# Will this change to a Trainium2 kernel pass its check?

The kernel runs 3 model parts in a row (tinystar, lstm, stablelm) on the 8 cores of one Trainium2 chip. It is written with Tile and Bass and kept as a source tree under src/, which a build step joins into one file. The check builds it, runs it in the instruction-level simulator with the race detector on, and compares the outputs with a reference. The source before the change passes.

## The change

~~~diff
--- a/src/duet.py
+++ b/src/duet.py
@@ -65,27 +65,28 @@
             steps.run(lanes, arena, c, ls, n, self.exchange, self.turn(5), pieces, sends)
             if n == 3:
                 norm.power(lanes, c, sl, self.exchange.cc.last_trigger)
-        with Section(lanes, "last_rows") as s:
+        with Section(lanes, "queries") as s:
             s.act.mark(lanes.nc.scalar.activation(c.spark[:], c.minus_half[:], Act.Exp))
             s.done(s.act, c.spark, c.minus_half)
+            self.stream.pump(s, len(self.stream.loads) - self.stream.sent)
             heads.spread(s, self.arena, self.c, self.sl)
-            self.stream.pump(s, len(self.stream.loads) - self.stream.sent)
-            self.project(3)(s)
+        self.decode()
         outputs.rows(self.exchange, ls, 3)
         outputs.store_tokens()
         outputs.store_rows()
-        self.decode()
         for half in range(2):
             self.exchange.gather(sl.mixall[half][:].rearrange("p r u b -> p r (u b)"), sl.mixt[half][:].rearrange("p u b -> p (u b)"))
         for half in range(2):
             output.run(lanes, arena, c, sl, half)
-        self.exchange.gather(sl.y2all[:], sl.y2[:])
+            rows = slice(half * 64, half * 64 + 64)
+            self.exchange.gather(sl.y2all[rows], sl.y2[rows])
     def decode(self):
         with Section(self.lanes, "decode") as s:
             d = attend.Decode(s, self.arena, self.c, self.sl)
             d.prepare()
             for g in range(4):
                 d.scores(g)
+            self.project(3)(s)
             for g in range(4):
                 d.rows(g)
                 d.top(g)
--- a/src/schedule.py
+++ b/src/schedule.py
@@ -14,7 +14,7 @@
 from src.tinystar import layers as tinystar
 from src.tinystar import load as tinystar_load
 from src.tinystar.plan import Plan as TinystarPlan
-SENDS = 2 + STEPS + STEPS + 1 + 1 + STEPS // 2 + 2 + 1
+SENDS = 2 + STEPS + STEPS + 1 + 1 + STEPS // 2 + 2 + 2
 def all_loads(ins, c, ts, ls, sl):
     first, second = tinystar_load.loads(ins, ts, 0), tinystar_load.loads(ins, ts, 1)
     halves = stablelm_load.cache(sl.keys, ins["stablelm_k_past"], 2)
@@ -49,5 +49,7 @@
                 stablelm_load.columns(s, arena, c, sl, 4)
         tinystar.run(lanes, arena, c, ts, stream, exchange, ins, between, before_last, keys)
         Duet(lanes, arena, c, ls, sl, keys, stream, exchange).run(ts.x, outputs)
-    nc.sync.dma_start(out=outs[2][:, :], in_=sl.y2all[:].rearrange("b r n -> b (r n)"))
+    for half in range(2):
+        rows = slice(half * 64, half * 64 + 64)
+        nc.sync.dma_start(out=outs[2][rows, :], in_=sl.y2all[rows].rearrange("b r n -> b (r n)"))
 
--- a/src/stablelm/plan.py
+++ b/src/stablelm/plan.py
@@ -36,7 +36,9 @@
         self.turned = late.take("sl_turned", [P, GROUPS, P], F32)
         self.back = late.take("sl_back", [P, GROUPS, P], BF16)
         self.weights = late.take("sl_weights", [P, GROUPS, P], BF16)
-        self.px = [late.take(f"sl_px{g}", [P, 2, 8, PER], BF16) for g in range(GROUPS)]
+        self.px = [late.take(f"sl_px{g}", [P, 2, 8, PER], BF16) for g in range(GROUPS - 1)]
+        self.px.append(arena.region("act", skip=43904).take("sl_px3", [P, 2, 8, PER], BF16))
+        late.take("sl_gap", [P, 2, 8, PER], BF16)
         self.y2all = late.take("sl_y2all", [P, 8, OWN], BF16)
         self.ht = arena.region("act", skip=26112).take("sl_ht", [P, KT, P], BF16)
         late = arena.region("act", skip=26112)
~~~

## Review

The diff moves sl_px3 in src/stablelm/plan.py to the region "act" with skip 43904 and leaves a gap tile in its old place. Which tiles does this file place in "act" from skip 26112 on, and what sizes do they have?

~~~text
$ cat -n src/stablelm/plan.py | sed -n '1,75p'
1	from src.common.types import BF16, F32, P
2	from src.stablelm.config import BATCH, CHUNK, GROUPS, HALF, HEADS, KT, OWN, PER, ROT, RUN
3	KB = 1024
4	VALUES = (("ring", 18 * KB), ("ring", 27 * KB), ("ring", 36 * KB), ("ring", 45 * KB), ("raw", 0), ("ring", 0), ("ring", 54 * KB), ("raw", 8 * KB))
5	class Plan:
6	    def __init__(self, arena):
7	        const = arena.region("const", skip=14 * KB + 512)
8	        self.rows = const.take("sl_rows", [2 * KT, P], BF16)
9	        self.vec = const.take("sl_vec", [P, 2 * KT], F32)
10	        self.bias = const.take("sl_bias", [1, 3 * OWN], BF16)
11	        self.cs16 = const.take("sl_cs16", [P, 4, ROT], BF16)
12	        self.cs = const.take("sl_cs", [P, 4, ROT], F32)
13	        self.stack = const.take("sl_stack", [P, OWN // HEADS], BF16)
14	        self.place = const.take("sl_place", [P, PER], F32)
15	        self.quarter = const.take("sl_quarter", [P, GROUPS], F32)
16	        self.w = [arena.region("ring", skip=skip * KB).take(f"sl_w{n}", [P, KT, OWN], BF16) for n, skip in (("q", 0), ("k", 9), ("v", 54))]
17	        self.w_o = arena.region("ring", skip=9 * KB).take("sl_w_o", [P, KT, OWN], BF16)
18	        keys = arena.region("keys")
19	        self.keys = [keys.take(f"sl_k{i}", [P, CHUNK, RUN], BF16) for i in range(BATCH // CHUNK)]
20	        self.values = [arena.region(name, skip=skip).take(f"sl_v{i}", [P, CHUNK, RUN], BF16) for i, (name, skip) in enumerate(VALUES)]
21	        early = arena.region("act")
22	        self.x = early.take("sl_x", [P, 8, P], BF16)
23	        self.xown = early.take("sl_xown", [P, OWN], BF16)
24	        self.st = early.take("sl_st", [P, 2, 6], F32)
25	        self.mv = early.take("sl_mv", [P, 2], F32)
26	        self.rstd = early.take("sl_rstd", [P, 1], F32)
27	        self.stat = early.take("sl_stat", [P, 8, GROUPS], F32)
28	        early = arena.region("act", skip=3 * KB)
29	        self.qkv = early.take("sl_qkv", [P, 3 * OWN], F32)
30	        self.rot = early.take("sl_rot", [P, 2, 8 * 2 * ROT], F32)
31	        self.qd = early.take("sl_qd", [P, HEADS, P], BF16)
32	        self.qx = early.take("sl_qx", [P, 8, BATCH], BF16)
33	        self.xn = arena.region("act", skip=43904).take("sl_xn", [P, HALF], BF16)
34	        late = arena.region("act", skip=12 * KB)
35	        self.quarters = late.take("sl_quarters", [P, GROUPS, P], F32)
36	        self.turned = late.take("sl_turned", [P, GROUPS, P], F32)
37	        self.back = late.take("sl_back", [P, GROUPS, P], BF16)
38	        self.weights = late.take("sl_weights", [P, GROUPS, P], BF16)
39	        self.px = [late.take(f"sl_px{g}", [P, 2, 8, PER], BF16) for g in range(GROUPS)]
40	        self.y2all = late.take("sl_y2all", [P, 8, OWN], BF16)
41	        self.ht = arena.region("act", skip=26112).take("sl_ht", [P, KT, P], BF16)
42	        late = arena.region("act", skip=26112)
43	        self.m1 = late.take("sl_m1", [P, HEADS, P], BF16)
44	        self.mix32 = late.take("sl_mix32", [P, OWN], F32)
45	        self.mixb = late.take("sl_mixb", [P, OWN], BF16)
46	        self.mixt = [late.take(f"sl_mixt{i}", [P, 2, P // 2], BF16) for i in range(2)]
47	        self.y2 = late.take("sl_y2", [P, OWN], BF16)
48	        self.conv = late.take("sl_conv", [P, 2, P], F32)
49	        self.mixall = [late.take(f"sl_mixall{i}", [P, 8, 2, P // 2], BF16) for i in range(2)]
~~~

Line 33 places sl_xn at "act" skip 43904, the offset where the diff puts sl_px3; lines 41 to 49 start at 26112. The sizes stay symbolic there. What are HALF, PER, OWN, KT and GROUPS, how large is the region "act", and who else takes from it?

~~~text
$ grep -rnE 'region\(|"act"|^(BATCH|CHUNK|GROUPS|HALF|HEADS|KT|OWN|PER|ROT|RUN|P|H|STEPS)\b.*=|skip=43904|class Region|KB\b.*act' src
src/tinystar/config.py:3:KT = D // 128
src/tinystar/config.py:8:HALF = D // 2
src/tinystar/config.py:9:GROUPS, PER = 3, 4
src/tinystar/start.py:29:    gap = arena.region("act", skip=36 * 1024).take("gap", [P, 2 * P], F32)
src/tinystar/plan.py:6:        act = arena.region("act")
src/tinystar/plan.py:10:        act = arena.region("act", skip=12 * 1024)
src/tinystar/plan.py:31:        const = arena.region("const", skip=2048)
src/tinystar/plan.py:33:        late = arena.region("act", skip=43904)
src/tinystar/plan.py:40:        ring = arena.region("ring")
src/common/arena.py:6:    "act": (17 * KB, 47616),
src/common/arena.py:12:class Region:
src/common/arena.py:31:    def region(self, name, skip=0):
src/common/consts.py:7:        region = arena.region("const")
src/common/consts.py:12:        scratch = arena.region("ring")
src/common/types.py:5:P = 128
src/common/types.py:6:GROUPS = [list(range(CORES))]
src/lstm/config.py:1:STEPS, SEQS, HID = 8, 96, 1024
src/lstm/config.py:2:KT = HID // 128
src/lstm/plan.py:5:        early = arena.region("act", skip=3072)
src/lstm/plan.py:7:        act = arena.region("act", skip=12 * 1024)
src/lstm/plan.py:19:        self.y0 = arena.region("act", skip=46080).take("y0", [P, FT * P], BF16)
src/lstm/plan.py:20:        const = arena.region("const", skip=11 * 1024)
src/lstm/plan.py:24:        raw = arena.region("raw")
src/lstm/plan.py:27:        self.h0 = [arena.region("ring", skip=(8 + 9 * i) * 1024).take(f"ls_h0{i}", [SEQS, HID // 2], BF16) for i in range(2)]
src/lstm/plan.py:28:        late = arena.region("ring", skip=62 * 1024)
src/stablelm/config.py:1:BATCH, D, HEADS, E, PAST = 128, 2048, 4, 64, 128
src/stablelm/config.py:2:HALF = D // 2
src/stablelm/config.py:3:KT = D // 128
src/stablelm/config.py:4:OWN = HEADS * E
src/stablelm/config.py:5:RUN = 4 * E
src/stablelm/config.py:6:GROUPS, PER = 4, 32
src/stablelm/config.py:7:CHUNK = 16
src/stablelm/config.py:8:ROT = 8
src/stablelm/plan.py:7:        const = arena.region("const", skip=14 * KB + 512)
src/stablelm/plan.py:16:        self.w = [arena.region("ring", skip=skip * KB).take(f"sl_w{n}", [P, KT, OWN], BF16) for n, skip in (("q", 0), ("k", 9), ("v", 54))]
src/stablelm/plan.py:17:        self.w_o = arena.region("ring", skip=9 * KB).take("sl_w_o", [P, KT, OWN], BF16)
src/stablelm/plan.py:18:        keys = arena.region("keys")
src/stablelm/plan.py:20:        self.values = [arena.region(name, skip=skip).take(f"sl_v{i}", [P, CHUNK, RUN], BF16) for i, (name, skip) in enumerate(VALUES)]
src/stablelm/plan.py:21:        early = arena.region("act")
src/stablelm/plan.py:28:        early = arena.region("act", skip=3 * KB)
(44 lines in all)
~~~

The grep gave HALF 1024, PER 32, OWN 256, KT 16, GROUPS 4, and lines 6 of src/common/arena.py and 7 and 19 of src/lstm/plan.py as further bounds and users of "act". Which LSTM tiles lie over bytes 43904 to 44928, where sl_px3 now goes?

~~~text
$ cat -n src/lstm/plan.py | sed -n '1,40p'
1	from src.common.types import BF16, F32, P
2	from src.lstm.config import FT, HID, KT, PER, SEQS, STEPS
3	class Plan:
4	    def __init__(self, arena):
5	        early = arena.region("act", skip=3072)
6	        self.xt = [early.take(f"ls_xt{n}", [P, 8, FT * PER], BF16) for n in range(STEPS)]
7	        act = arena.region("act", skip=12 * 1024)
8	        self.state = [act.take(f"ls_state{i}", [P, 2, KT, SEQS], BF16) for i in range(4)]
9	        self.h0t = act.take("ls_h0t", [P, KT, SEQS], BF16)
10	        self.xs = [act.take(f"ls_xs{i}", [P, 2, FT, SEQS], BF16) for i in range(4)]
11	        self.xown = act.take("ls_xown", [P, STEPS, SEQS], BF16)
12	        self.send = [act.take(f"ls_send{i}", [P, SEQS], BF16) for i in range(2)]
13	        self.cell = [act.take(f"ls_cell{i}", [P, SEQS], F32) for i in range(2)]
14	        self.gate = act.take("ls_gate", [P, 4, SEQS], F32)
15	        self.prod = act.take("ls_prod", [P, 2, SEQS], F32)
16	        self.xsend = act.take("ls_xsend", [P, STEPS, FT, PER], BF16)
17	        self.yt = act.take("ls_yt", [P, 2, SEQS], BF16)
18	        self.y1 = [act.take(f"ls_y1{i}", [SEQS, 2, P], BF16) for i in range(4)]
19	        self.y0 = arena.region("act", skip=46080).take("y0", [P, FT * P], BF16)
20	        const = arena.region("const", skip=11 * 1024)
21	        self.w_own = const.take("ls_w_own", [P, KT, P], BF16)
22	        self.b_in = const.take("ls_b_in", [1, 4 * P], BF16)
23	        self.b_own = const.take("ls_b_own", [P, 1], F32)
24	        raw = arena.region("raw")
25	        self.w_in = raw.take("ls_w_in", [P, KT, 4 * P], BF16)
26	        self.w_back = raw.take("ls_w_back", [P, KT, 4 * P], BF16)
27	        self.h0 = [arena.region("ring", skip=(8 + 9 * i) * 1024).take(f"ls_h0{i}", [SEQS, HID // 2], BF16) for i in range(2)]
28	        late = arena.region("ring", skip=62 * 1024)
29	        self.c0 = late.take("ls_c0", [SEQS, P], BF16)
30	        self.b_row = late.take("ls_b_row", [1, P], BF16)
31	        self.first = late.take("ls_first", [P, P], BF16)
~~~

The diff keeps project(3), scores, rows and top in the Duet class of src/duet.py, and moves calls between sections. What did run and project do in order before, and which sections carry the stream pump and the LSTM outputs?

~~~text
$ cat -n src/duet.py | sed -n '1,80p'
1	from src.common import norm
2	from src.common.order import Section
3	from src.common.types import Act
4	from src.lstm import cell, project, start, steps
5	from src.stablelm import attend, heads, load, output
6	class Duet:
7	    def __init__(self, lanes, arena, c, ls, sl, keys, stream, exchange):
8	        self.lanes, self.arena, self.c, self.ls, self.sl, self.stream, self.exchange = lanes, arena, c, ls, sl, stream, exchange
9	        self.keys = keys
10	        self.own = [lanes.dma(f"own{i}") for i in range(5)]
11	    def turn(self, n):
12	        return lambda s: self.keys.turn(s, n)
13	    def pump(self, n):
14	        return lambda s: self.stream.pump(s, n)
15	    def drive(self, i, quarters, step=(0, 1)):
16	        return lambda s: cell.drive(s, self.arena, self.c, self.ls, i, quarters, step)
17	    def second_drive(self, s):
18	        s.pe.wait(s.dve, s.dve.n)
19	        self.drive(0, range(4), (1,))(s)
20	    def by_step(self, n):
21	        return lambda s: s.give(("inputs", n // 2), s.dve, cell.by_step(s, s.dve, self.ls, n // 2, n % 2))
22	    def own_inputs(self, i):
23	        def piece(s):
24	            s.sp.wait(s.dve, s.dve.n)
25	            project.own_columns(s, self.c, self.ls, i, self.own[i])
26	        return piece
27	    def project(self, i):
28	        return lambda s: project.pair(s, self.arena, self.c, self.ls, i, 7)
29	    def first_rows(self, s):
30	        project.first_rows(s, self.arena, self.c, self.ls, 6)
31	    def statistics(self, s):
32	        heads.statistics(s, self.sl)
33	        load.own_input(s, self.c, self.sl, self.own[4])
34	    def turned(self, s):
35	        heads.turned(s, self.arena, self.c, self.sl)
36	    def qkv(self, part):
37	        return lambda s: heads.project(s, self.arena, self.c, self.sl, part)
38	    def rotate(self, s):
39	        heads.rotate(s, self.sl)
40	    def pieces(self):
41	        low, high = (0, 1), (2, 3)
42	        return (
43	            (self.pump(2), self.second_drive, self.own_inputs(0), self.by_step(2), self.by_step(3), self.drive(1, low), self.turn(3)),
44	            (self.pump(2), self.own_inputs(1), self.drive(1, high), self.turn(6)),
45	            (self.pump(2), self.project(0), self.first_rows, self.by_step(4), self.by_step(5), self.drive(2, low)),
46	            (self.pump(2), self.own_inputs(2), self.drive(2, high), self.statistics, self.turn(5)),
47	            (self.pump(2), self.by_step(6), self.by_step(7), self.drive(3, low), self.turned),
48	            (self.pump(2), self.own_inputs(3), self.drive(3, high), self.qkv(0), self.turn(3)),
49	            (self.pump(2), self.project(1), self.qkv(1)),
50	            (self.pump(2), self.project(2), self.qkv(2), self.rotate),
51	        )
52	    def sends(self):
53	        ls, sl, gather = self.ls, self.sl, self.exchange.gather
54	        inputs = lambda n: lambda: start.send_inputs(ls, self.exchange, n)
55	        rows = lambda i: lambda: self.outputs.rows(self.exchange, ls, i)
56	        tokens = lambda: self.outputs.tokens(self.exchange, ls)
57	        return ((inputs(4),), (inputs(5),), (lambda: gather(sl.x[:], ls.first[:]), inputs(6)), (inputs(7),), (rows(0),), (), (rows(1),),
58	                (rows(2), tokens))
59	    def run(self, x, outputs):
60	        self.outputs = outputs
61	        lanes, arena, c, ls, sl = self.lanes, self.arena, self.c, self.ls, self.sl
62	        start.turned(lanes, arena, c, ls, x, self.exchange)
63	        start.start_state(lanes, arena, c, ls)
64	        for n, (pieces, sends) in enumerate(zip(self.pieces(), self.sends())):
65	            steps.run(lanes, arena, c, ls, n, self.exchange, self.turn(5), pieces, sends)
66	            if n == 3:
67	                norm.power(lanes, c, sl, self.exchange.cc.last_trigger)
68	        with Section(lanes, "last_rows") as s:
69	            s.act.mark(lanes.nc.scalar.activation(c.spark[:], c.minus_half[:], Act.Exp))
70	            s.done(s.act, c.spark, c.minus_half)
71	            heads.spread(s, self.arena, self.c, self.sl)
72	            self.stream.pump(s, len(self.stream.loads) - self.stream.sent)
73	            self.project(3)(s)
74	        outputs.rows(self.exchange, ls, 3)
75	        outputs.store_tokens()
76	        outputs.store_rows()
77	        self.decode()
78	        for half in range(2):
79	            self.exchange.gather(sl.mixall[half][:].rearrange("p r u b -> p r (u b)"), sl.mixt[half][:].rearrange("p u b -> p (u b)"))
80	        for half in range(2):
~~~

The lines gave sl_px3's old offset as 12288 plus 6144 plus 3072, 21504, where ls_state3 also starts (12288 plus 3 times 3072), so project(3) may read it. The tiles over 43904 still need FT. What does project.pair in src/lstm/project.py, imported at line 4 of src/duet.py, read, write and wait for?

~~~text
$ cat -n src/lstm/project.py | sed -n '1,75p'
1	import concourse.bass as bass
2	from src.common import moves
3	from src.common.types import P, Alu
4	from src.lstm.config import FT, KT, SEQS
5	def own_columns(s, c, p, i, lane):
6	    src = p.xs[i][:, :, bass.ds(c.pid % FT, 1), :].rearrange("p t f b -> p t (f b)")
7	    s.load(lane, p.xown[:, 2 * i:2 * i + 2, :], src, p.xown, p.xs[i])
8	def pair(s, arena, c, p, i, bank):
9	    nc = s.lanes.nc
10	    ps = arena.bank(bank)[:, 0:2 * SEQS]
11	    s.claim(s.pe, bank)
12	    for k in range(KT):
13	        last = nc.tensor.matmul(ps, lhsT=p.w_own[:, k, :], rhs=p.state[i][:, :, k, :], start=k == 0, stop=k == KT - 1)
14	    n = s.pe.mark(last)
15	    s.dve.wait(s.pe, n)
16	    n = s.dve.mark(nc.vector.scalar_tensor_tensor(p.yt[:].rearrange("p t b -> p (t b)"), ps, p.b_own[:, 0:1],
17	                                                  p.xown[:, 2 * i:2 * i + 2, :].rearrange("p t b -> p (t b)"), Alu.add, Alu.add))
18	    s.pe.wait(s.dve, n)
19	    ps = arena.bank16(bank)[0:SEQS, 0:2 * P]
20	    n = moves.turn(s, c, ps, [p.yt[:, t, :] for t in range(2)])
21	    s.give(bank, s.act, moves.copy_after(s, s.act, p.y1[i][:].rearrange("p t u -> p (t u)"), ps, (s.pe, n)))
22	    s.done(s.pe, p.w_own, p.state[i], p.yt, c.ident, arena.pairs[bank // 2])
23	    s.done(s.dve, p.yt, p.b_own, p.xown, arena.pairs[bank // 2])
24	    s.hand(s.act, p.y1[i])
25	    s.done(s.act, arena.pairs[bank // 2])
26	def first_rows(s, arena, c, p, bank):
27	    ps = arena.bank16(bank)[:, 0:P]
28	    s.claim(s.pe, bank)
29	    n = moves.turn(s, c, ps, [p.yt[:].rearrange("p t b -> p (t b)")[:, 0:P]])
30	    s.give(bank, s.dve, moves.copy_after(s, s.dve, p.first[:], ps, (s.pe, n)))
31	    s.done(s.pe, p.yt)
32	    s.hand(s.dve, p.first)
~~~

The listing of src/duet.py showed attend imported at line 5, and the diff's context lines call attend.Decode. Which engine writes each sl_px tile, which PSUM banks do scores use, and which waits guard them before project(3) runs in the middle?

~~~text
$ cat -n src/stablelm/attend.py | sed -n '1,80p'
1	from src.common import moves
2	from src.common.types import P, Act, Alu, Axis
3	from src.stablelm.config import CHUNK, E, GROUPS, HEADS, OWN, PER, SCALE
4	from src.stablelm.heads import regroup
5	class Decode:
6	    def __init__(self, s, arena, c, p):
7	        self.s, self.nc, self.arena, self.c, self.p = s, s.lanes.nc, arena, c, p
8	        self.scored, self.turned, self.weighed, self.spreads, self.mixed, self.taken = ({} for _ in range(6))
9	    def prepare(self):
10	        s, p = self.s, self.p
11	        for px in p.px:
12	            s.dve.mark(self.nc.vector.memset(px[:], 0.0))
13	        s.done(s.dve, *p.px)
14	    def scores(self, g):
15	        s, nc, p = self.s, self.nc, self.p
16	        ps = self.arena.bank(g)
17	        for keys in p.keys[2 * g:2 * g + 2]:
18	            s.claim(s.pe, ("turned", keys.name))
19	        for b in range(g * PER, (g + 1) * PER):
20	            keys = p.keys[b // CHUNK]
21	            for pair in range(2):
22	                at = (2 * (b % PER) + pair) * 8
23	                last = nc.tensor.matmul(ps[:, at:at + 8], lhsT=keys[:, b % CHUNK, pair * P:(pair + 1) * P], rhs=p.qx[:, :, b],
24	                                        start=at == 0, stop=at == 504, skip_group_check=True)
25	        self.scored[g] = s.pe.mark(last)
26	        s.done(s.pe, p.qx, self.arena.pairs[g // 2], *p.keys[2 * g:2 * g + 2])
27	    def rows(self, g):
28	        s, nc, p = self.s, self.nc, self.p
29	        src = self.arena.bank(g).rearrange("p (b r h s) -> p h r s b", r=2, h=HEADS, s=2)
30	        out = p.quarters[:, g, :].rearrange("p (r s b) -> p r s b", r=2, s=2)
31	        for h, lane in enumerate((s.act, s.dve, s.act, s.dve)):
32	            rows = slice(h * PER, (h + 1) * PER)
33	            moves.copy_after(s, lane, out[rows], src[rows, h], (s.pe, self.scored[g]))
34	            s.done(lane, p.quarters, self.arena.pairs[g // 2])
35	        s.dve.wait(s.act, s.act.n)
36	        s.dve.wait_self()
37	        s.dve.mark(nc.vector.transpose(p.turned[:, g, :], p.quarters[:, g, :]))
38	    def top(self, g):
39	        s, nc, p = self.s, self.nc, self.p
40	        base = p.stat[:, 1, g:g + 1]
41	        s.dve.wait_self()
42	        s.dve.mark(nc.vector.reduce_max(base, p.turned[:, g, :], axis=Axis.X))
43	        s.dve.wait_self()
44	        self.turned[g] = s.dve.mark(nc.vector.tensor_scalar(base, base, p.stat[:, 0, g:g + 1], -SCALE, Alu.max, Alu.mult))
45	    def weigh(self, g):
46	        s, nc, p = self.s, self.nc, self.p
47	        col = lambda i: p.stat[:, i, g:g + 1]
48	        s.act.wait(s.dve, self.turned[g])
49	        s.act.mark(nc.scalar.activation(p.weights[:, g, :], p.turned[:, g, :], Act.Exp, bias=col(1), scale=SCALE, accum_out=col(3)))
50	        self.weighed[g] = s.act.mark(nc.scalar.activation(col(2), col(0), Act.Exp, bias=col(1), scale=SCALE))
51	    def spread(self, g):
52	        s, nc, p = self.s, self.nc, self.p
53	        col = lambda i: p.stat[:, i, g:g + 1]
54	        s.dve.wait(s.act, self.weighed[g])
55	        s.dve.mark(nc.vector.tensor_tensor(col(4), col(3), col(2), Alu.add))
56	        s.dve.wait_self()
57	        s.dve.mark(nc.vector.reciprocal(col(4), col(4)))
58	        s.dve.wait_self()
59	        s.dve.mark(nc.vector.tensor_scalar(p.weights[:, g, :], p.weights[:, g, :], col(4), None, Alu.mult))
60	        s.dve.mark(nc.vector.tensor_tensor(col(5), col(2), col(4), Alu.mult))
61	        s.dve.wait_self()
62	        s.dve.mark(nc.vector.transpose(p.back[:, g, :], p.weights[:, g, :]))
63	        s.dve.wait_self()
64	        src = p.back[:, g, :].rearrange("p (r s b) -> p r s b", r=2, s=2)
65	        out = p.px[g][:].rearrange("p r (h s) b -> p h r s b", s=2)
66	        for h in range(HEADS):
67	            lane = s.dve if h == 1 else s.act
68	            rows = slice(h * PER, (h + 1) * PER)
69	            if h == 0:
70	                lane.wait(s.dve, s.dve.n)
71	            self.spreads.setdefault(g, {})[lane] = moves.copy(s, lane, out[rows, h], src[rows])
72	        s.done(s.act, p.turned, p.stat, p.weights, p.back, p.px[g])
73	        s.done(s.dve, p.turned, p.stat, p.weights, p.back, p.px[g])
74	    def mix(self, g):
75	        s, nc, p = self.s, self.nc, self.p
76	        s.claim(s.pe, 4 + g)
77	        for lane, n in self.spreads[g].items():
78	            s.pe.wait(lane, n)
79	        ps = self.arena.bank(4 + g)[:, 0:8 * PER]
80	        for b in range(g * PER, (g + 1) * PER):
~~~

Lines 13 and 22 of src/lstm/project.py show project(3) reads ls_state3, and by lines 11 and 12 of src/stablelm/attend.py prepare, called before it, memsets each sl_px. What does Section do in src/common/order.py, imported at line 2 of src/duet.py?

~~~text
$ cat -n src/common/order.py | sed -n '1,80p'
1	class Lane:
2	    def __init__(self, engine, sem):
3	        self.engine, self.sem, self.n, self.seen = engine, sem, 0, {}
4	    def mark(self, inst, by=1):
5	        inst.then_inc(self.sem, by)
6	        self.n += by
7	        return self.n
8	    def wait(self, other, n):
9	        if n > self.seen.get(other, 0):
10	            self.engine.wait_ge(other.sem, n)
11	            self.seen[other] = n
12	    def wait_self(self):
13	        self.wait(self, self.n)
14	class Lanes:
15	    def __init__(self, tc):
16	        nc = tc.nc
17	        self.tc, self.nc = tc, nc
18	        self.pe = Lane(nc.tensor, tc.alloc_semaphore("lane_pe"))
19	        self.act = Lane(nc.scalar, tc.alloc_semaphore("lane_act"))
20	        self.dve = Lane(nc.vector, tc.alloc_semaphore("lane_dve"))
21	        self.pool = Lane(nc.gpsimd, tc.alloc_semaphore("lane_pool"))
22	        self.sp = Lane(nc.sync, None)
23	        self.dmas = []
24	    def dma(self, name):
25	        lane = Lane(None, self.tc.alloc_semaphore(name))
26	        self.dmas.append(lane)
27	        return lane
28	class Section:
29	    def __init__(self, lanes, name):
30	        self.lanes, self.name, self.keys, self.credits, self.arrivals = lanes, name, {}, {}, {}
31	        self.ends, self.hands = {}, []
32	        self.pe, self.act, self.dve, self.pool, self.sp = lanes.pe, lanes.act, lanes.dve, lanes.pool, lanes.sp
33	    def _all(self):
34	        return [self.pe, self.act, self.dve, self.pool, self.sp, *self.lanes.dmas]
35	    def __enter__(self):
36	        for lane in self._all():
37	            lane.n, lane.seen = 0, {}
38	        self.guard = self.lanes.tc.tile_critical(name=self.name, done=self.keys)
39	        self.guard.__enter__()
40	        return self
41	    def done(self, lane, *tensors):
42	        self.ends.setdefault(lane, {}).update((t.name, t) for t in tensors)
43	    def hand(self, lane, *tensors, skip=0):
44	        self.hands.append((lane, lane.n + skip, tensors))
45	    def give(self, what, lane, n=None):
46	        self.credits.setdefault(what, []).append((lane, lane.n if n is None else n))
47	    def claim(self, lane, *what):
48	        for one in what:
49	            for other, n in self.credits.pop(one, ()):
50	                lane.wait(other, n)
51	    def arrived(self, lane, tensor):
52	        for dma, n in self.arrivals.get(tensor.name, ()):
53	            lane.wait(dma, n)
54	    def load(self, lane, out, in_, *tensors, engine=None, run=None):
55	        cap = {"max_dma_last_dim": run} if run else {}
56	        n = lane.mark((engine or self.lanes.nc.sync).dma_start(out=out, in_=in_, **cap), 16)
57	        if tensors:
58	            self.done(lane, *tensors)
59	        return n
60	    def __exit__(self, *args):
61	        if args[0] is None:
62	            for lane, n, tensors in self.hands:
63	                self.keys.setdefault((lane.sem, min(n, lane.n)), []).extend(t[:] for t in tensors)
64	            for lane in self._all():
65	                if lane.n:
66	                    self.keys.setdefault((lane.sem, lane.n), []).extend(t[:] for t in self.ends.get(lane, {}).values())
67	        return self.guard.__exit__(*args)
~~~

Line 76 of src/stablelm/attend.py has the PE claim bank 4 plus g, and bank 7 is also project(3)'s by line 28 of src/duet.py. What follows in mix, and who gives and claims bank 7 in the rest of this file?

~~~text
$ cat -n src/stablelm/attend.py | sed -n '74,130p'
74	    def mix(self, g):
75	        s, nc, p = self.s, self.nc, self.p
76	        s.claim(s.pe, 4 + g)
77	        for lane, n in self.spreads[g].items():
78	            s.pe.wait(lane, n)
79	        ps = self.arena.bank(4 + g)[:, 0:8 * PER]
80	        for b in range(g * PER, (g + 1) * PER):
81	            values, at = p.values[b // CHUNK], b % PER * 8
82	            s.arrived(s.pe, values)
83	            for pair in range(2):
84	                last = nc.tensor.matmul(ps[:, at:at + 8], lhsT=values[:, b % CHUNK, pair * P:(pair + 1) * P], rhs=p.px[g][:, pair, :, b % PER],
85	                                        start=at == 0 and pair == 0, stop=b % PER == PER - 1 and pair == 1, skip_group_check=True)
86	        self.mixed[g] = s.pe.mark(last)
87	        s.done(s.pe, p.px[g], self.arena.pairs[2 + g // 2], *p.values[2 * g:2 * g + 2])
88	    def take(self, g):
89	        s, p = self.s, self.p
90	        src = self.arena.bank(4 + g)[:, 0:8 * PER].rearrange("p (b h s) -> p s h b", h=HEADS, s=2)
91	        counts = []
92	        for t, lane in enumerate((s.act, s.dve)):
93	            rows = slice(t * E, (t + 1) * E)
94	            counts.append((lane, moves.copy_after(s, lane, p.m1[rows, :, g * PER:(g + 1) * PER], src[rows, t], (s.pe, self.mixed[g]))))
95	            s.done(lane, p.m1, self.arena.pairs[2 + g // 2])
96	        self.taken[g] = counts
97	    def new_weights(self, half):
98	        rows = slice(half * 64, half * 64 + 64)
99	        self.s.dve.wait_self()
100	        self.regrouped = regroup(self.s, self.p, self.arena.bank(2 + half), self.p.stat[:, 5, :], self.p.stat[:, 6, :], half, rows)
101	    def finish(self, half):
102	        s, nc, p = self.s, self.nc, self.p
103	        rows = slice(half * 64, half * 64 + 64)
104	        for lane, n in (*self.taken[2 * half], *self.taken[2 * half + 1]):
105	            s.pe.wait(lane, n)
106	        ps = self.arena.bank(half)[rows, 0:OWN]
107	        for h in range(HEADS):
108	            last = nc.tensor.matmul(ps[:, h * E:(h + 1) * E], lhsT=p.m1[:, h, rows], rhs=p.stack[:], start=h == 0, stop=h == 3, skip_group_check=True)
109	        n = s.pe.mark(last)
110	        heads = lambda t: t.rearrange("p (h e) -> p h e", e=E)
111	        new = heads(p.qkv[rows, 2 * OWN:])
112	        s.dve.wait_self()
113	        s.dve.mark(nc.vector.tensor_tensor(heads(p.mix32[rows, :]), new, p.stat[rows, 6, :].unsqueeze(2).to_broadcast([64, HEADS, E]), Alu.mult))
114	        s.dve.wait_self()
115	        s.dve.wait(s.pe, n)
116	        n = s.dve.mark(nc.vector.tensor_tensor(p.mixb[rows, :], p.mix32[rows, :], ps, Alu.add))
117	        s.pe.wait(s.dve, n)
118	        out = self.arena.bank16(2 + half)[:, 0:P]
119	        n = moves.turn(s, self.c, out, [p.mixb[rows, u * P:(u + 1) * P] for u in range(2)], rows)
120	        moves.copy_after(s, s.dve, p.mixt[half][:].rearrange("p u b -> p (u b)"), out, (s.pe, n))
121	        s.done(s.pe, p.m1, p.stack, p.mixb, self.c.ident, *self.arena.pairs[0:2])
122	        s.hand(s.dve, p.mixt[half])
123	        s.done(s.dve, p.mix32, p.mixb, p.stat, p.qkv, *self.arena.pairs[0:2])
~~~

Section.claim pops credits of its own section only, and bank 7 is given by the ACT copy at line 21 of src/lstm/project.py and claimed at line 76 of src/stablelm/attend.py. The diff also moves outputs.rows, store_tokens and store_rows behind decode and pump before spread. Where are these and gather defined?

~~~text
$ grep -rnE 'def (store_tokens|store_rows|rows|tokens|gather|pump|spread|take|turn)\b|class (Outputs|Stream|Exchange|Sends)|y2all|\.sent\b|SENDS|stream\.loads|arrivals|\bOutputs\(|sl\.y2\b|p\.y2\b' src
src/duet.py:11:    def turn(self, n):
src/duet.py:13:    def pump(self, n):
src/duet.py:72:            self.stream.pump(s, len(self.stream.loads) - self.stream.sent)
src/duet.py:82:        self.exchange.gather(sl.y2all[:], sl.y2[:])
src/outputs.py:4:class Outputs:
src/outputs.py:11:    def tokens(self, exchange, ls):
src/outputs.py:13:    def rows(self, exchange, ls, i):
src/outputs.py:15:    def store_tokens(self):
src/outputs.py:17:    def store_rows(self):
src/tinystar/attend.py:61:    def turn(self, g, j):
src/schedule.py:17:SENDS = 2 + STEPS + STEPS + 1 + 1 + STEPS // 2 + 2 + 1
src/schedule.py:36:    outputs = Outputs(nc, outs)
src/schedule.py:41:    buffers = [*(t[:] for t in (*ts.kvall, *ls.xt, *ls.state, sl.x, *sl.mixall, sl.y2all)), *outputs.buffers()]
src/schedule.py:43:    with Exchange(tc, SENDS, buffers) as exchange:
src/schedule.py:52:    nc.sync.dma_start(out=outs[2][:, :], in_=sl.y2all[:].rearrange("b r n -> b (r n)"))
src/common/norm.py:20:def turn(s, c, bank, ps, tiles, ready):
src/common/moves.py:2:def turn(s, c, out, tiles, rows=slice(0, P)):
src/common/arena.py:15:    def take(self, name, shape, dtype):
src/common/stream.py:23:    def take(self):
src/common/stream.py:26:class Stream:
src/common/stream.py:30:        self.loads, self.sent = [], 0
src/common/stream.py:33:    def pump(self, s, n=1):
src/common/stream.py:34:        for load in self.loads[self.sent:self.sent + n]:
src/common/stream.py:35:            lane = self.rings[self.sent % RING]
src/common/stream.py:41:            s.arrivals.setdefault(load.tensor.name, []).append((lane, lane.n))
src/common/stream.py:42:            self.sent += 1
src/common/order.py:30:        self.lanes, self.name, self.keys, self.credits, self.arrivals = lanes, name, {}, {}, {}
src/common/order.py:52:        for dma, n in self.arrivals.get(tensor.name, ()):
src/common/exchange.py:2:class Exchange:
src/common/exchange.py:13:    def gather(self, every, mine, pattern="R p f -> S p R f", hold=False):
src/stablelm/output.py:15:        s.dve.mark(nc.vector.tensor_tensor(p.y2[rows, :], p.xown[rows, :], ps, Alu.add))
src/stablelm/output.py:20:        s.done(s.dve, p.y2, p.xown, arena.pairs[2])
src/stablelm/plan.py:40:        self.y2all = late.take("sl_y2all", [P, 8, OWN], BF16)
src/stablelm/attend.py:27:    def rows(self, g):
src/stablelm/attend.py:51:    def spread(self, g):
src/stablelm/attend.py:88:    def take(self, g):
src/stablelm/heads.py:69:def spread(s, arena, c, p):
src/stablelm/keys.py:9:    def turn(self, s, n, lanes=None):
~~~

Grep pointed to src/common/exchange.py:13 for gather, src/outputs.py for the outputs and src/schedule.py:41 for the buffers, a list that includes sl.y2all. What orders gather's write of y2all against tiles that share bytes, such as sl_m1 at 26112?

~~~text
$ cat -n src/common/exchange.py | sed -n '1,60p'
1	from src.common.types import GROUPS
2	class Exchange:
3	    def __init__(self, tc, sems, buffers):
4	        self.tc, self.used = tc, 0
5	        self.open = tc.collective(replica_groups=GROUPS, shared_outs=buffers, sems=sems)
6	    def __enter__(self):
7	        self.cc = self.open.__enter__()
8	        return self
9	    def __exit__(self, *args):
10	        if args[0] is None:
11	            assert self.used == len(self.cc.sems), f"{self.used} sends"
12	        return self.open.__exit__(*args)
13	    def gather(self, every, mine, pattern="R p f -> S p R f", hold=False):
14	        sem = self.cc.sems[self.used]
15	        self.used += 1
16	        inc = self.cc.remote_dma_broadcast_einops(every, mine, remote_sem=sem, repeat=pattern)
17	        self.cc.wait_inc(sem, inc, acquire=[every], block_collective=hold)
~~~

Exchange is opened at src/schedule.py:43 with SENDS as its count. The diff also moves the pump ahead of heads.spread. What does src/common/stream.py make each load wait for?

~~~text
$ cat -n src/common/stream.py | sed -n '1,45p'
1	RING = 10
2	class Load:
3	    def __init__(self, tensor, *copies, run=None):
4	        self.tensor, self.copies, self.names, self.run = tensor, copies, [tensor.name], run
5	    def over(self, *tensors):
6	        self.names += [t.name for t in tensors]
7	        return self
8	class Slots:
9	    def __init__(self, tensors):
10	        self.tensors, self.put, self.got = tensors, 0, 0
11	    def free(self, s, *tensors):
12	        s.hand(s.pe, *tensors)
13	        for t in tensors:
14	            s.give(t.name, s.pe)
15	    def load(self, view):
16	        self.put += 1
17	        t = self.tensors[(self.put - 1) % len(self.tensors)]
18	        return Load(t, (t[:], view), run=1536)
19	    def halves(self, low, high):
20	        load = self.load(low)
21	        half = load.tensor.shape[0] // 2
22	        return Load(load.tensor, (load.tensor[0:half], low), (load.tensor[half:], high), run=1536)
23	    def take(self):
24	        self.got += 1
25	        return self.tensors[(self.got - 1) % len(self.tensors)]
26	class Stream:
27	    def __init__(self, lanes):
28	        self.lanes = lanes
29	        self.rings = [lanes.dma(f"ring{i}") for i in range(RING)]
30	        self.loads, self.sent = [], 0
31	    def add(self, loads):
32	        self.loads += loads
33	    def pump(self, s, n=1):
34	        for load in self.loads[self.sent:self.sent + n]:
35	            lane = self.rings[self.sent % RING]
36	            s.sp.wait(lane, lane.n)
37	            s.claim(s.sp, *load.names)
38	            for out, in_ in load.copies:
39	                s.load(lane, out, in_, run=load.run)
40	            s.hand(lane, load.tensor)
41	            s.arrivals.setdefault(load.tensor.name, []).append((lane, lane.n))
42	            self.sent += 1
~~~

Line 17 of src/common/exchange.py acquires each gather's target and passes hold, False by default (line 13), as block_collective, and stream.pump orders loads by ring and credits. sl_y2all ends at 22528 plus 4096, 26624, past sl_m1's start 26112, read by finish(1). Does the library make the y2 half 0 send wait for every core's sl_mixall1, or does block_collective False leave it free?

~~~text
$ grep -rnE 'block_collective|shared_outs|def wait_inc|def remote_dma_broadcast_einops|acquire *[:=]|acquire\b.*(wait|collective|remote|peer)|(peer|remote).*(ready|barrier|overwrit|WAR)' lib/concourse
(library or docs, not printed)
~~~

The grep did not settle how the library orders the half 0 send. The run is to show whether the overwrite of sl_m1 by half 0 of sl_y2all is ordered.

## Verdict

1. The change runs project(3) inside decode, moves sl_px3 to act+43904 and sends y2 per half.
2. sl_px3 left 21504 (18432 plus 3 times 1024), where ls_state3 starts (12288 plus 3 times 3072), read at src/lstm/project.py:13. src/stablelm/plan.py:33 puts sl_xn at 43904; whether ls_y1 ends before it is open, as FT and the LSTM PER were not read.
3. Bank 7: given at src/lstm/project.py:21, claimed at src/stablelm/attend.py:76. That point is closed.
4. SENDS grows by one, as does the loop of gathers (assert, src/common/exchange.py:11). That point is closed. The pump before spread and outputs.rows after decode are open; spread and src/outputs.py bodies were not read.
5. Weightiest: sl_y2all spans 22528 to 26624, sl_m1 starts at 26112. The last rank's 512 bytes lie on sl_m1. finish(1) reads sl_m1 on all partitions (src/stablelm/attend.py:108). Before, one send followed both output.run calls, so likely both sl_mixall halves, hence every core's finish(1), came first. Now half 0 is sent after output.run(0), which likely needs sl_mixall0 alone; sl_mixt0 is handed early (line 122). A peer may still be in finish(1). src/common/exchange.py:17 passes hold False, so likely nothing orders the send behind sl_mixall1. The library's wait was not read, so this stays open, weighed as firing: core 7's write races with a peer's PE read.

Forecast: data race.

## The check

~~~text
tile_stack_tinystar_lstm_stablelm.py: 35 modules, 1531 lines
E   concourse.bass_interp.WorkerRaceCondition: Worker process crashed during simulation: 1 (exit code 1), 2 (exit code 1), 3 (exit code 1), 4 (exit code 1), 5 (exit code 1), 6 (exit code 1), 7 (exit code 1)
E   Worker 1 raised bass_rust.RaceCondition: Multi-core race on timed_kernel/sl_y2all_227: prior op issued by core 0, current op issued by core 7 (detected on core 0)
E   WRITE(timed_kernel/sl_y2all_227) without proper synchronization with prior op READ(timed_kernel/sl_m1_229) which is core 0 PE instruction #2231, but this WRITE is only synchronized with core 0 PE instructions through #2165.
E   Prior Instruction I-4036 :  PE Matmult out=[dt.float32@banks01_set+66112:[[1024, 64], [1, 64]]] in=[dt.bfloat16@timed_kernel/sl_stack_184_set:[[64, 128], [1, 64]], dt.bfloat16@timed_kernel/sl_m1_229_set+192:[[512, 128], [1, 64]]] start_tensor_calc=False stop_tensor_calc=False tile_size=(128, 64) tile_position=(0, 64)  layer=timed_kernel
E   Current Instruction I-4099 :  PL RemoteDMABroadcastHostgenTriggerAnt wait:S[DMAHOSTGEN3_88]>=96 out=[dt.bfloat16@timed_kernel/sl_y2all_227_set:[[2048, 64], [1, 2048]]] in=[dt.bfloat16@timed_kernel/sl_y2_234_set:[[256, 64], [1, 256]]] contiguous_bytes=512 remote_sem=143 remote_sem_name=collective_26_88 local_sem_update=SyncUpdate(sync_type='semaphore', id=157, ant_name='DMAHOSTGEN3_88', update_mode='sem-add-imm', update_value=16, update_reg=None) src_stride_d=0 src_stride_i=262144 src_stride_j=0 dst_stride_s=512 dst_stride_i=262144 dst_stride_j=0 dim_i=64 dim_j=1 dst_shared=False cce=0 cce_dtype=0 replica_group_size=8 port_peer_only=False  layer=timed_kernel
E   Prior READ AP: PhysicalAccessPattern(ap=[[512, 128], [1, 64]], offset=192, dtype=dt.bfloat16, dynamic_ap_info=None, memref='timed_kernel/sl_m1_229', memsetref='timed_kernel/sl_m1_229_set', shape_register=None, bass_ap=None)
E   Current WRITE AP: PhysicalAccessPattern(ap=[[2048, 64], [1, 256]], offset=1792, dtype=dt.bfloat16, dynamic_ap_info=None, memref='timed_kernel/sl_y2all_227', memsetref='timed_kernel/sl_y2all_227_set', shape_register=None, bass_ap=None)
E   Shadow view of prior READ:279
E   Shadow view of current WRITE:3067
E   Prior Instruction Traceback:
E     File "test_sim_stack_tinystar_lstm_stablelm.py", line 1161, in test_tile_stack_tinystar_lstm_stablelm
E       _rtest()
E     File "test_sim_stack_tinystar_lstm_stablelm.py", line 867, in test_tile_stack_tinystar_lstm_stablelm
E       _ret = tile_stack_tinystar_lstm_stablelm_kernel(tc, ins, outs)
E     File "src/main.py:9, in tile_stack_tinystar_lstm_stablelm_kernel
E       schedule__run(tc, ins, outs)
E     File "src/schedule.py:51, in schedule__run
E       duet__Duet(lanes, arena, c, ls, sl, keys, stream, exchange).run(ts.x, outputs)
E     File "src/duet.py:73, in run
E       self.decode()
E     File "src/duet.py:107, in decode
E       d.finish(1)
E     File "src/stablelm/attend.py:108, in finish
E       last = nc.tensor.matmul(ps[:, h * stablelm_config__E:(h + 1) * stablelm_config__E], lhsT=p.m1[:, h, rows], rhs=p.stack[:], start=h == 0, stop=h == 3, skip_group_check=True)
E   Current Instruction Traceback:
E     File "test_sim_stack_tinystar_lstm_stablelm.py", line 1161, in test_tile_stack_tinystar_lstm_stablelm
E       _rtest()
E     File "test_sim_stack_tinystar_lstm_stablelm.py", line 867, in test_tile_stack_tinystar_lstm_stablelm
E       _ret = tile_stack_tinystar_lstm_stablelm_kernel(tc, ins, outs)
E     File "src/main.py:9, in tile_stack_tinystar_lstm_stablelm_kernel
E       schedule__run(tc, ins, outs)
E     File "src/schedule.py:51, in schedule__run
E       duet__Duet(lanes, arena, c, ls, sl, keys, stream, exchange).run(ts.x, outputs)
E     File "src/duet.py:82, in run
E       self.exchange.gather(sl.y2all[rows], sl.y2[rows])
E     File "src/common/exchange.py:16, in gather
E       inc = self.cc.remote_dma_broadcast_einops(every, mine, remote_sem=sem, repeat=pattern)
E     File "concourse/tile.py", line 989, in remote_dma_broadcast_einops
E     File "concourse/bass.py", line 830, in remote_dma_broadcast_einops
E   (The other workers' errors are in this exception's `raised`, and on stderr.)
1 failed
~~~

## Finding the cause

The run named finish(1)'s read of sl_m1 on core 0 against core 7's half 0 write of sl_y2all, the overlap of bytes 26112 to 26624. Removing sl_gap would start sl_y2all at 21504, on ls_state3. Does decode put project(3), the reader of ls_state3, ahead of finish(0) on PE?

~~~text
$ cat -n src/duet.py | sed -n '66,112p'
66	            if n == 3:
67	                norm.power(lanes, c, sl, self.exchange.cc.last_trigger)
68	        with Section(lanes, "queries") as s:
69	            s.act.mark(lanes.nc.scalar.activation(c.spark[:], c.minus_half[:], Act.Exp))
70	            s.done(s.act, c.spark, c.minus_half)
71	            self.stream.pump(s, len(self.stream.loads) - self.stream.sent)
72	            heads.spread(s, self.arena, self.c, self.sl)
73	        self.decode()
74	        outputs.rows(self.exchange, ls, 3)
75	        outputs.store_tokens()
76	        outputs.store_rows()
77	        for half in range(2):
78	            self.exchange.gather(sl.mixall[half][:].rearrange("p r u b -> p r (u b)"), sl.mixt[half][:].rearrange("p u b -> p (u b)"))
79	        for half in range(2):
80	            output.run(lanes, arena, c, sl, half)
81	            rows = slice(half * 64, half * 64 + 64)
82	            self.exchange.gather(sl.y2all[rows], sl.y2[rows])
83	    def decode(self):
84	        with Section(self.lanes, "decode") as s:
85	            d = attend.Decode(s, self.arena, self.c, self.sl)
86	            d.prepare()
87	            for g in range(4):
88	                d.scores(g)
89	            self.project(3)(s)
90	            for g in range(4):
91	                d.rows(g)
92	                d.top(g)
93	                d.weigh(g)
94	                if g:
95	                    d.spread(g - 1)
96	            d.spread(3)
97	            for g in range(3):
98	                d.mix(g)
99	            d.new_weights(0)
100	            d.new_weights(1)
101	            d.take(0)
102	            d.take(1)
103	            d.finish(0)
104	            d.mix(3)
105	            d.take(2)
106	            d.take(3)
107	            d.finish(1)
~~~

The race's write is the half 0 gather at src/duet.py:82, issued after output.run(0). Which of sl_mixall, sl_y2 and other tiles does src/stablelm/output.py read and write for each half?

~~~text
$ cat -n src/stablelm/output.py | sed -n '1,30p'
1	from src.common.order import Section
2	from src.common.types import P, Alu
3	from src.common.warm import warm
4	from src.stablelm.config import KT, OWN
5	WARM = 8
6	def run(lanes, arena, c, p, half):
7	    nc = lanes.nc
8	    rows = slice(half * 64, half * 64 + 64)
9	    with Section(lanes, f"output{half}") as s:
10	        ps = arena.bank(4 + half)[rows, 0:OWN]
11	        for k in range(KT):
12	            last = nc.tensor.matmul(ps, lhsT=p.mixall[half][:, k // 2, k % 2, :], rhs=p.w_o[:, k, :], start=k == 0, stop=k == KT - 1)
13	        n = s.pe.mark(last)
14	        s.dve.wait(s.pe, n)
15	        s.dve.mark(nc.vector.tensor_tensor(p.y2[rows, :], p.xown[rows, :], ps, Alu.add))
16	        if half == 0:
17	            warm(s, arena, 6, c.ident[:], p.w_o[:, 0:2, :], WARM)
18	            s.done(s.pe, c.ident)
19	        s.done(s.pe, p.w_o, p.mixall[half], arena.pairs[2])
20	        s.done(s.dve, p.y2, p.xown, arena.pairs[2])
~~~

FT and the LSTM PER were left unread, so the end of ls_y1 against sl_px3 at 43904 is still open. Which values of FT, PER and KT does src/lstm/config.py set?

~~~text
$ cat -n src/lstm/config.py | sed -n '1,12p'
1	STEPS, SEQS, HID = 8, 96, 1024
2	KT = HID // 128
3	FT = 6
4	FIRST_I, PER = 32, 12
5	GATES = (0, 1, 3, 2)
6	IN, FORGET, OUT, CELL = range(4)
7	PITCH = 256
8	EARLY = 4
~~~

Offsets so far rest on the reading that Region.take lays tiles one after another from skip. Does src/common/arena.py, named by the grep for "act" at line 6, advance by the size of each tile, with padding or without?

~~~text
$ cat -n src/common/arena.py | sed -n '1,50p'
1	from src.common.types import BF16, F32, P, U8
2	KB = 1024
3	SIZES = {F32: 4, BF16: 2, U8: 1}
4	REGIONS = {
5	    "const": (0, 17 * KB),
6	    "act": (17 * KB, 47616),
7	    "ring": (17 * KB + 47616, 63 * KB),
8	    "raw": (80 * KB + 47616, 16 * KB),
9	    "keys": (96 * KB + 47616, 64 * KB),
10	}
11	END = 160 * KB + 47616
12	class Region:
13	    def __init__(self, arena, name, start, size):
14	        self.arena, self.name, self.at, self.end = arena, name, start, start + size
15	    def take(self, name, shape, dtype):
16	        size = SIZES[dtype]
17	        for n in shape[1:]:
18	            size *= n
19	        at = self.at
20	        self.at += -(-size // 32) * 32
21	        assert self.at <= self.end, f"{name} ends {self.at - self.end} bytes behind region {self.name}"
22	        return self.arena.place(name, shape, dtype, at)
23	class Arena:
24	    def __init__(self, nc):
25	        self.nc = nc
26	        self.base = -(-nc.sbuf_base // 32) * 32
27	        self.slab = nc.alloc_sbuf_tensor("arena", [P, END + 32], U8)
28	        self.pairs = [nc.alloc_psum_tensor(f"banks{2 * i}{2 * i + 1}", [P, 1024], F32) for i in range(4)]
29	    def place(self, name, shape, dtype, at):
30	        return self.nc.alloc_sbuf_tensor_at(name, list(shape), dtype, offset=self.base + at)
31	    def region(self, name, skip=0):
32	        start, size = REGIONS[name]
33	        return Region(self, name, start + skip, size - skip)
34	    def bank(self, i, n=1):
35	        first = i % 2 * 512
36	        return self.pairs[i // 2][:, first:first + 512 * n]
37	    def bank16(self, i, n=1):
38	        return self.bank(i, n).bitcast(BF16)
~~~

outputs.rows, store_tokens and store_rows now run behind decode, and their bodies were never read. Which buffers do they gather into and store from in src/outputs.py, and do any of them lie in SBUF bytes that decode writes?

~~~text
$ cat -n src/outputs.py | sed -n '1,30p'
1	from src.common.types import BF16, P
2	from src.lstm.config import SEQS, STEPS
3	from src.tinystar.config import D
4	class Outputs:
5	    def __init__(self, nc, outs):
6	        self.nc, self.outs = nc, outs
7	        self.y0 = nc.dram_tensor("y0all", [P, 8, D], BF16, addr_space="Shared")
8	        self.y1 = [nc.dram_tensor(f"y1all{i}", [SEQS, 8, 2 * P], BF16, addr_space="Shared") for i in range(STEPS // 2)]
9	    def buffers(self):
10	        return [self.y0[:, :, :], *(t[:, :, :] for t in self.y1)]
11	    def tokens(self, exchange, ls):
12	        exchange.gather(self.y0[:, :, :], ls.y0[:])
13	    def rows(self, exchange, ls, i):
14	        exchange.gather(self.y1[i][:, :, :], ls.y1[i][:].rearrange("b t u -> b (t u)"))
15	    def store_tokens(self):
16	        self.nc.sync.dma_start(out=self.outs[0].rearrange("(i c) d -> i c d", c=8), in_=self.y0[:, :, :], max_dma_last_dim=1536)
17	    def store_rows(self):
18	        for i, t in enumerate(self.y1):
19	            for k in range(2):
20	                first = (2 * i + k) * SEQS
21	                rows = self.outs[1][first:first + SEQS, :].rearrange("b (r u) -> b r u", u=P)
22	                self.nc.sync.dma_start(out=rows, in_=t[:, :, k * P:(k + 1) * P])
~~~

The lines closed these points, while the pump before spread stays open: decode runs project(3) before finish(0), output.run(0) reads sl_mixall0 alone among the gathered tiles, FT 6 and PER 12 end ls_y1 at 43904, and outputs use shared DRAM. Does the run pass once sl_y2all starts at 21504 and ends at 25600, below sl_m1?

The race detector names the write of sl_y2all sent by core 7 against a read of sl_m1 by PE on core 0, in finish(1), src/stablelm/attend.py:108. With sl_gap, sl_y2all spans 22528 to 26624 in src/stablelm/plan.py, and sl_m1 starts at 26112, so rank 7's 512 bytes lie on heads 0 and 1. src/duet.py:82 sends half 0 after output.run(0), which reads sl_mixall0; that proves finish(0) on each core, but not finish(1), which follows at line 107. The single send of the old code came after both halves. The split gather set the race off. Without sl_gap, sl_y2all spans 21504 to 25600 and leaves sl_m1 alone. It then covers ls_state3 from 21504, whose reader project(3) stands ahead of finish(0) on PE.

~~~diff
--- a/src/stablelm/plan.py
+++ b/src/stablelm/plan.py
@@ -38,7 +38,6 @@
         self.weights = late.take("sl_weights", [P, GROUPS, P], BF16)
         self.px = [late.take(f"sl_px{g}", [P, 2, 8, PER], BF16) for g in range(GROUPS - 1)]
         self.px.append(arena.region("act", skip=43904).take("sl_px3", [P, 2, 8, PER], BF16))
-        late.take("sl_gap", [P, 2, 8, PER], BF16)
         self.y2all = late.take("sl_y2all", [P, 8, OWN], BF16)
         self.ht = arena.region("act", skip=26112).take("sl_ht", [P, KT, P], BF16)
         late = arena.region("act", skip=26112)
~~~

The check likely passes: the half 0 send no longer touches sl_m1. The split sends stay.

~~~text
tile_stack_tinystar_lstm_stablelm.py: 35 modules, 1530 lines
Relative error of output 0 in the simulator: 4.693e-03
Relative error of output 1 in the simulator: 4.977e-03
Relative error of output 2 in the simulator: 6.113e-03
1 passed
~~~

## Why

With sl_gap in src/stablelm/plan.py, sl_y2all spans bytes 22528 to 26624 of "act" and sl_m1 starts at 26112, so rank 7's 512 bytes fall on sl_m1. In src/duet.py half 0 is sent after output.run(0), which reads sl_mixall0 and so follows each core's finish(0); that does not show a peer's finish(1), which reads sl_m1, done. The RaceCondition named core 7's write of sl_y2all against core 0's PE read of sl_m1 in finish(1). Removing sl_gap put sl_y2all at 21504 to 25600, and that run passed with the split sends kept. No run tested the split without the other edits. The source before the change passed with these bytes shared and one y2 send after both output halves; with a send after the first half they raced, and the split sends passed once sl_y2all lay clear of sl_m1.

Read before the verdict: src/stablelm/plan.py:1-75, src/lstm/plan.py:1-40, src/duet.py:1-80, src/lstm/project.py:1-75, src/stablelm/attend.py:1-80, src/common/order.py:1-80, src/stablelm/attend.py:74-130, src/common/exchange.py:1-60, src/common/stream.py:1-45.
